# Will this change to a Trainium2 kernel pass its check?

The kernel runs 3 model parts in a row (mamba780, stable3, mt5d) on the 8 cores of one Trainium2 chip. It is written with Tile and Bass and kept as a source tree under src/, which a build step joins into one file. The check builds it, runs it in the instruction-level simulator with the race detector on, and compares the outputs with a reference. The source before the change passes.

## The change

~~~diff
--- /dev/null
+++ b/src/common/clock.py
@@ -0,0 +1,10 @@
+from src.common.arena import BF16
+COLUMNS = 256
+def warm(g, bank, count):
+    k, out = g.consts, g.arena.bank(bank)[:, :COLUMNS]
+    for _ in range(count):
+        g.nc.tensor.matmul(out, k.ident[:], k.ones32[:].bitcast(BF16), start=True, stop=True)
+    if count:
+        g.pe.up(g.nc.tensor.matmul(out, k.ident[:], k.ones32[:].bitcast(BF16), start=True, stop=True))
+        g.finished(k.ident, k.ones32, g.arena.pairs[bank // 2])
+
--- a/src/mamba780/finish.py
+++ b/src/mamba780/finish.py
@@ -2,10 +2,10 @@
 from src.common.arena import F32
 from src.mamba780 import config as c
 Act, Alu, Axis = mybir.ActivationFunctionType, mybir.AluOpType, mybir.AxisListType
-def finish(g, p):
+def finish(g, p, at):
     nc, k, pe, act, dve = g.nc, g.consts, g.pe, g.act, g.dve
     ps = g.arena.bank(0)[:, :c.OUT]
-    sq = dve.up(nc.vector.tensor_reduce(p.sq[:], p.every[:, :, c.OUT:].bitcast(F32).rearrange("p r c -> p (r c)"), Axis.X, Alu.add))
+    sq = at.arrived = dve.up(nc.vector.tensor_reduce(p.sq[:], p.every[:, :, c.OUT:].bitcast(F32).rearrange("p r c -> p (r c)"), Axis.X, Alu.add))
     nc.scalar.wait_ge(dve.sem, sq)
     log = act.up(nc.scalar.activation(p.sq_log[:], p.sq[:], Act.Ln, scale=1.0 / c.INNER, bias=k.eps5[:]))
     nc.scalar.wait_ge(act.sem, log)
--- a/src/mamba780/gate.py
+++ b/src/mamba780/gate.py
@@ -4,7 +4,7 @@
 def gate(g, p, at):
     nc, pe, act, dve = g.nc, g.pe, g.act, g.dve
     shape = [128, c.TILES, 128]
-    ps = g.arena.bank(5)[:, :c.OWN].rearrange("p (m t) -> p m t", m=c.TILES)
+    ps = g.arena.bank(3)[:, :c.OWN].rearrange("p (m t) -> p m t", m=c.TILES)
     nc.tensor.wait_ge(*at.w_z)
     for m in range(c.TILES):
         for kt in range(c.KT):
@@ -18,5 +18,5 @@
     sg = dve.up(nc.vector.scalar_tensor_tensor(p.sg[:], p.gate_tanh[:], 1.0, p.gate[:], Alu.add, Alu.mult))
     nc.vector.wait_ge(dve.sem, max(sg, at.vectors))
     at.sg = dve.up(nc.vector.tensor_tensor(p.sgo[:], p.sg[:], p.g_o.unsqueeze(2).to_broadcast(shape), Alu.mult))
-    g.finished(p.w_z, p.xt, p.gate, p.gate_tanh, p.sg, p.sgo, g.vectors.columns, p.rb, g.arena.pairs[2])
+    g.finished(p.w_z, p.xt, p.gate, p.gate_tanh, p.sg, p.sgo, g.vectors.columns, p.rb, g.arena.pairs[1])
 
--- a/src/mamba780/load.py
+++ b/src/mamba780/load.py
@@ -21,7 +21,7 @@
 def weights(g, p, ins, at, pid):
     u = ins["mamba780_w_u"].rearrange("(p k) c -> p k c", k=c.KT)
     at.w_pair = g.stream.load(p.w_pair, p.w_pair[:], u[:, :, c.INNER:])
+    at.w_z = g.stream.load(p.w_z, p.w_z[:], ins["mamba780_w_z"].rearrange("(p k) c -> p k c", k=c.KT))
     at.w_val = g.stream.load(p.w_val, p.w_val[:], u[:, :, bass.ds(pid * c.OWN, c.OWN)])
-    at.w_z = g.stream.load(p.w_z, p.w_z[:], ins["mamba780_w_z"].rearrange("(p k) c -> p k c", k=c.KT))
     at.w_o = g.stream.load(p.w_o, p.w_o[:], ins["mamba780_w_o"].rearrange("(j p) c -> p j c", p=128))
 
--- a/src/schedule.py
+++ b/src/schedule.py
@@ -2,6 +2,7 @@
 from concourse import mybir
 import concourse.bass as bass
 from src.common import consts
+from src.common.clock import warm
 from src.common.tables import EXP_TANH, LOG_EXP, switch
 from src.mamba780 import conv, decay, finish, gate, links, mix
 from src.mamba780 import load as m_load
@@ -28,48 +29,56 @@
         m_load.weights(g, m, ins, at, at.pid)
         at.rows = g.stream.vectors("rows", nc.sync, g.vectors.loads)
         g.stream.vectors("s_vectors", nc.sync, s_load.vectors(s, ins))
-        s_load.cache(g, s.k, ins["stable3_k_past"])
-        s_load.projections(g, s, ins)
+        s_load.cache(g, s.k[:3], ins["stable3_k_past"])
         switch(g, LOG_EXP)
         at.ready = consts.build(g)
         at.cleared = links.clear(g, m)
         masks.masks(g, s, at)
+        nc.tensor.wait_ge(g.pool.sem, at.ready["ones32"])
+        warm(g, 5, 14)
         conv.diagonals(g, m, at, range(3, 5), at.early, 7)
         m_norm.norm(g, m, at)
         decay.steps(g, m, at)
         switch(g, EXP_TANH)
         conv.diagonals(g, m, at, range(0, 3), at.late, 6)
         at.pair = conv.conv(g, m, at, m.w_pair, at.w_pair, (3, 2), (4, 5))
+        at.vectors = g.vectors.turn(g, at.rows, 7)
+        decay.fade(g, m, at)
+        gate.gate(g, m, at)
+        links.links(g, m, at)
         conv.skips(g, m, at)
-        decay.fade(g, m, at)
-        links.links(g, m, at)
         at.val = conv.conv(g, m, at, m.w_val, at.w_val, (0, 3), (6, 7))
         links.weighted(g, m, at)
-        at.vectors = g.vectors.turn(g, at.rows, 2)
-        gate.gate(g, m, at)
         mix.mix(g, m, at)
         mix.parts(g, m, at)
         switch(g, LOG_EXP)
     x.deal(m.every[:].bitcast(INT32), m.mine[:].bitcast(INT32), "R p S c -> S p R c")
     with g.section("turn a"):
-        turns.turn("ADADADADAD")
+        turns.turn("ADADAD", 0)
     with g.section("mamba out"):
-        finish.finish(g, m)
+        finish.finish(g, m, at)
+        nc.sync.wait_ge(g.dve.sem, at.arrived)
+        s_load.cache(g, s.k[:4], ins["stable3_k_past"], 3)
     x.gather(m.y0[:], m.y[:], "R p c -> S p R c")
     nc.gpsimd.dma_start(out=by_core(outs[0][:, :]), in_=m.y0[:])
     with g.section("turn b"):
-        turns.turn("ADADADADAD")
+        turns.turn("ADADAD", 2)
 def stable(g, m, s, t, at, x, ins, outs, turns):
     nc = g.nc
     with g.section("attention"):
         own = s_load.residual(g, s, m.y0, nc.gpsimd.partition_id())
         s_norm.stats(g, s, at, m.y0)
-        turns.turn("DA")
+        nc.sync.wait_ge(g.dve.sem, at.arrived)
+        s_load.cache(g, s.k, ins["stable3_k_past"], 4)
+        s_load.projections(g, s, ins)
+        turns.turn("DA", 2)
         s_norm.norm(g, s, at, m.y0)
-        turns.turn("ADA")
-        project.project(g, s, at, range(0, 2))
-        turns.turn("DADAD")
-        project.project(g, s, at, range(2, 5))
+        turns.turn("ADADADAD", 2)
+        project.project(g, s, at, range(0, 1))
+        turns.turn("DADA", 0)
+        project.project(g, s, at, range(1, 3))
+        turns.turn("DADA", 0)
+        project.project(g, s, at, range(3, 5))
         v_loads = s_load.cache(g, s.v[:5], ins["stable3_v_past"])
         nc.sync.wait_ge(g.pe.sem, at.h_read)
         s_load.head_weights(g, s, ins, at.pid)
@@ -77,13 +86,25 @@
         nc.sync.wait_ge(g.dve.sem, at.h)
         v_loads += s_load.cache(g, s.v, ins["stable3_v_past"], 5)
         values.clear(g, s, at)
-        project.keep_values(g, s, at)
-        project.turn(g, s, at)
+        project.turn(g, s, at, 0)
         queries.queries(g, s, at)
+        project.turn(g, s, at, 1)
+        project.product(g, s, at)
         softmax.new_scores(g, s, at)
+        scored = []
         for n in range(sc.THIRDS):
+            if n == 2:
+                scores.rows(g, s, at, 0, scored[0])
             scores.scores(g, s, at, turns, n)
-            softmax.softmax(g, s, at, n)
+            scored.append(at.scored)
+        softmax.powers(g, s, at, 0)
+        scores.rows(g, s, at, 1, scored[1])
+        softmax.weights(g, s, at, 0)
+        softmax.powers(g, s, at, 1)
+        scores.rows(g, s, at, 2, scored[2])
+        softmax.weights(g, s, at, 1)
+        softmax.powers(g, s, at, 2)
+        softmax.weights(g, s, at, 2)
         for n in range(sc.THIRDS):
             values.values(g, s, at, v_loads, n)
         values.new_weights(g, s, at)
@@ -117,9 +138,6 @@
         own_attention.scores(g, t, at)
         own_attention.mix(g, t, at)
     x.gather(every1, t.mix[:], "R p t -> S p R t")
-    with g.section("rest out"):
-        out.out(g, s, s.y_rest, s.x_rest, s.wo_rest, 2, sc.REST_OUT)
-    x.gather(t.rests[:], s.y_rest[:], "R p c -> S p R c")
     with g.section("cross attention"):
         halves = add_out.add_out(g, t, at, t.every1, t.wo, t.x, t.x1)
         t_norm.norm(g, t, at, t.x1, 1, halves)
@@ -134,6 +152,9 @@
         cross_attention.softmax(g, t, at)
         cross_attention.mix(g, t, at)
     x.gather(every2, t.cmix[:], "R p t -> S p R t")
+    with g.section("rest out"):
+        out.out(g, s, s.y_rest, s.x_rest, s.wo_rest, 2, sc.REST_OUT)
+    x.gather(t.rests[:], s.y_rest[:], "R p c -> S p R c")
     with g.section("forward"):
         halves = add_out.add_out(g, t, at, t.every2, t.wco, t.x1, t.x2)
         for half in halves:
@@ -154,7 +175,7 @@
     x.gather(t.last[:], t.y[:], "R p c -> S p R c")
     nc.sync.dma_start(out=by_core(outs[2][:, :]), in_=t.last[:])
 def run(g, m, s, t, x, ins, outs):
-    at = SimpleNamespace(pb={}, st={}, diag={})
+    at = SimpleNamespace(pb={}, st={}, diag={}, powers={})
     m.g_o = g.vectors.add(ins["mamba780_g_o"])
     t.gains = [g.vectors.add(ins["mt5d_" + name]) for name in ("g_a", "g_c", "g_m")]
     turns = keys.Keys(g, s)
--- a/src/stable3/keys.py
+++ b/src/stable3/keys.py
@@ -1,9 +1,10 @@
 from src.common.arena import BF16
+from src.common.clock import warm
 from src.stable3 import config as c
 class Keys:
     def __init__(self, g, p):
         self.g, self.p, self.count, self.free, self.turned, self.open = g, p, 0, [None, None], {}, None
-    def turn(self, engines):
+    def turn(self, engines, warm_bank=None):
         g = self.g
         nc, pe, act, dve = g.nc, g.pe, g.act, g.dve
         if self.open is not g.open:
@@ -19,6 +20,8 @@
             for i in range(8):
                 last = nc.tensor.transpose(ps[:, 128 * i:128 * i + 128], flat[:, 128 * i:128 * i + 128], g.consts.ident[:])
             done = pe.up(last)
+            if warm_bank is not None:
+                warm(g, warm_bank, 2)
             count, engine, copy = (act, nc.scalar, nc.scalar.copy) if letter == "A" else (dve, nc.vector, nc.vector.tensor_copy)
             engine.wait_ge(pe.sem, done)
             self.free[side] = self.turned[letter] = count.sem, count.up(copy(flat, ps))
--- a/src/stable3/norm.py
+++ b/src/stable3/norm.py
@@ -7,7 +7,7 @@
     x = y0[:].rearrange("p r c -> p (r c)")
     at.sin = pool.up(nc.gpsimd.tensor_scalar(p.turn[:, 1, :c.ROT], p.turn[:, 1, :c.ROT], -1.0, None, Alu.mult))
     at.gain = pool.up(nc.gpsimd.tensor_copy(p.gain[:], p.gb[:]))
-    sums = dve.up(nc.vector.tensor_reduce(p.sums[:], x.rearrange("p (i c) -> p i c", i=3), Axis.X, Alu.add))
+    sums = at.arrived = dve.up(nc.vector.tensor_reduce(p.sums[:], x.rearrange("p (i c) -> p i c", i=3), Axis.X, Alu.add))
     nc.vector.wait_ge(dve.sem, sums)
     mean = dve.up(nc.vector.scalar_tensor_tensor(p.sums[:], p.sums[:], 1.0, p.weights[:], Alu.mult, Alu.mult, accum_out=p.mean[:]))
     nc.scalar.wait_ge(dve.sem, mean)
@@ -29,7 +29,7 @@
     nc.tensor.wait_ge(dve.sem, at.h)
     nc.vector.wait_ge(pool.sem, at.gain)
     nc.scalar.wait_ge(pool.sem, at.gain)
-    for bank, tiles in ((0, range(0, 7)), (1, range(7, 13)), (5, range(13, c.KT))):
+    for bank, tiles in ((0, range(0, 6)), (1, range(6, 14)), (5, range(14, c.KT))):
         ps = g.arena.bank(bank, BF16)
         for i, kt in enumerate(tiles):
             turned = nc.tensor.transpose(ps[:, 128 * i:128 * i + 128], p.h[:, kt::c.KT], k.ident[:])
--- a/src/stable3/plan.py
+++ b/src/stable3/plan.py
@@ -17,8 +17,8 @@
             ("gb", [128, 2, c.KT], BF16), ("gain", [128, 2, c.KT], F32), ("turn", [c.B, 2, 2 * c.ROT], BF16),
             ("sums", [128, 3], F32), ("weights", [128, 3], F32), ("mean", [128, 1], F32), ("sq", [128, 2], F32), ("var", [128, 1], F32),
             ("log", [128, 1], F32), ("rstd", [128, 1], F32),
-            ("ht", [128, c.KT, c.B], BF16), ("qk", [c.B, 2, c.HEADS, c.HEAD], F32), ("swap", [c.B, 2, c.HEADS, 2, c.ROT], F32),
-            ("q", [c.B, c.OWN], BF16), ("v_new", [c.B, c.OWN], BF16), ("s_new", [c.B, c.HEADS], F32),
+            ("ht", [128, c.KT, c.B], BF16), ("qk", [c.B, 2, c.OWN], BF16), ("straight", [c.B, 2, c.HEADS, 2 * c.ROT], F32), ("swap", [c.B, 2, c.HEADS, 2, c.ROT], F32),
+            ("v_new", [c.B, c.OWN], BF16), ("s_new", [c.B, c.HEADS], F32),
             ("qt", [c.HEAD, c.B, c.HEADS], BF16), ("shift", [c.HEAD, 320], BF16),
             ("new", [128, c.THIRDS], F32), ("top", [128, c.THIRDS], F32), ("shift_by", [128, c.THIRDS], F32), ("total", [128, c.THIRDS], F32),
             ("p_new", [128, c.THIRDS], F32), ("inverse", [128, c.THIRDS], F32),
--- a/src/stable3/project.py
+++ b/src/stable3/project.py
@@ -13,35 +13,33 @@
                                     start=kt == 0, stop=kt == c.KT - 1)
     at.qkv = pe.up(last)
     g.finished(p.ht, *p.w[groups.start:groups.stop], *g.arena.pairs[1:3])
-def keep_values(g, p, at):
-    nc, pe, act = g.nc, g.pe, g.act
+def turn(g, p, at, i):
+    nc, pe, act, dve = g.nc, g.pe, g.act, g.dve
+    ps = g.arena.bank(2 + i)[:c.B, :c.OWN].rearrange("p (h e) -> p h e", h=c.HEADS)
+    out = p.qk[:, i].rearrange("p (h e) -> p h e", h=c.HEADS)
+    nc.vector.wait_ge(pe.sem, at.qkv)
+    nc.vector.wait_ge(g.pool.sem, at.sin)
+    shape = [c.B, c.HEADS, 2 * c.ROT]
+    dve.up(nc.vector.tensor_tensor(p.straight[:, i], ps[:, :, :2 * c.ROT], p.turn[:, 0, :].unsqueeze(1).to_broadcast(shape), Alu.mult))
+    for s in range(2):
+        sin = p.turn[:, 1, c.ROT * s:c.ROT * (s + 1)].unsqueeze(1).to_broadcast([c.B, c.HEADS, c.ROT])
+        crossed = dve.up(nc.vector.tensor_tensor(p.swap[:, i, :, s, :], ps[:, :, c.ROT * (1 - s):c.ROT * (2 - s)], sin, Alu.mult))
+    plain = dve.up(nc.vector.tensor_copy(out[:, :, 2 * c.ROT:], ps[:, :, 2 * c.ROT:]))
+    nc.vector.wait_ge(dve.sem, crossed)
+    at.turned = dve.up(nc.vector.tensor_tensor(out[:, :, :2 * c.ROT], p.straight[:, i], p.swap[:, i].rearrange("p h s r -> p h (s r)"), Alu.add))
+    g.finished(p.qk, p.turn, p.straight, p.swap, g.arena.pairs[1])
+def product(g, p, at):
+    nc, pe, act, dve = g.nc, g.pe, g.act, g.dve
     nc.scalar.wait_ge(pe.sem, at.qkv)
     act.up(nc.scalar.copy(p.v_new[:], g.arena.bank(4)[:c.B, :c.OWN]))
-    g.finished(p.v_new, g.arena.pairs[2])
-def turn(g, p, at):
-    nc, pe, act, dve = g.nc, g.pe, g.act, g.dve
-    both = g.arena.pairs[1][:c.B].rearrange("p (s x) -> p s x", s=2)[:, :, :c.OWN].rearrange("p s (h e) -> p s h e", h=c.HEADS)
-    nc.vector.wait_ge(pe.sem, at.qkv)
-    shape = [c.B, 2, c.HEADS, 2 * c.ROT]
-    straight = dve.up(nc.vector.tensor_tensor(p.qk[:, :, :, :2 * c.ROT], both[:, :, :, :2 * c.ROT], p.turn[:, 0, :].unsqueeze(1).unsqueeze(1).to_broadcast(shape), Alu.mult))
-    nc.vector.wait_ge(g.pool.sem, at.sin)
-    for s in range(2):
-        other = both[:, :, :, c.ROT * (1 - s):c.ROT * (2 - s)]
-        sin = p.turn[:, 1, c.ROT * s:c.ROT * (s + 1)].unsqueeze(1).unsqueeze(1).to_broadcast([c.B, 2, c.HEADS, c.ROT])
-        crossed = dve.up(nc.vector.tensor_tensor(p.swap[:, :, :, s, :], other, sin, Alu.mult))
-    plain = dve.up(nc.vector.tensor_copy(p.qk[:, :, :, 2 * c.ROT:], both[:, :, :, 2 * c.ROT:]))
-    nc.vector.wait_ge(dve.sem, crossed)
-    turned = p.qk[:, :, :, :2 * c.ROT]
-    added = dve.up(nc.vector.tensor_tensor(turned, turned, p.swap[:].rearrange("p i h s r -> p i h (s r)"), Alu.add))
-    nc.vector.wait_ge(dve.sem, added)
-    at.q = dve.up(nc.vector.tensor_copy(p.q[:], p.qk[:, 0].rearrange("p h e -> p (h e)")))
-    product = dve.up(nc.vector.tensor_tensor(p.product[:], p.qk[:, 0], p.qk[:, 1], Alu.mult))
-    nc.vector.wait_ge(dve.sem, product)
+    nc.vector.wait_ge(dve.sem, at.turned)
+    both = dve.up(nc.vector.tensor_tensor(p.product[:].rearrange("p h e -> p (h e)"), p.qk[:, 0], p.qk[:, 1], Alu.mult))
+    nc.vector.wait_ge(dve.sem, both)
     summed = dve.up(nc.vector.tensor_reduce(p.s_new[:], p.product[:], Axis.X, Alu.add))
     nc.vector.wait_ge(dve.sem, summed)
     shape = [c.B, 2, 16, 2]
     new = p.s_new[:].rearrange("p (a l) -> p a l", a=2).unsqueeze(2).to_broadcast(shape)
     for q in range(2):
         at.s_spread = dve.up(nc.vector.tensor_tensor(p.s_spread[:, q], p.by_seq[:, q].unsqueeze(1).unsqueeze(3).to_broadcast(shape), new, Alu.mult))
-    g.finished(p.qk, p.turn, p.swap, p.q, p.product, p.s_new, p.s_spread, p.by_seq, g.arena.pairs[1])
+    g.finished(p.v_new, p.qk, p.product, p.s_new, p.s_spread, p.by_seq, g.arena.pairs[2])
 
--- a/src/stable3/queries.py
+++ b/src/stable3/queries.py
@@ -3,9 +3,9 @@
 def queries(g, p, at):
     nc, k, pe, act, dve = g.nc, g.consts, g.pe, g.act, g.dve
     ps = g.arena.bank(5, BF16)[:c.HEAD, :c.HEADS * c.B]
-    nc.tensor.wait_ge(dve.sem, at.q)
+    nc.tensor.wait_ge(dve.sem, at.turned)
     for h in range(c.HEADS):
-        last = nc.tensor.transpose(ps[:, c.B * h:c.B * h + c.B], p.q[:, c.HEAD * h:c.HEAD * h + c.HEAD], k.ident[:c.B, :c.B])
+        last = nc.tensor.transpose(ps[:, c.B * h:c.B * h + c.B], p.qk[:, 0, c.HEAD * h:c.HEAD * h + c.HEAD], k.ident[:c.B, :c.B])
     done = pe.up(last)
     nc.vector.wait_ge(pe.sem, done)
     qt = dve.up(nc.vector.tensor_copy(p.qt[:], ps.rearrange("p (h b) -> p b h", h=c.HEADS)))
@@ -21,5 +21,5 @@
         engine.wait_ge(pe.sem, done)
         free[side] = count.sem, count.up(copy(p.qb[:, i].rearrange("p m x -> p (m x)"), out))
     at.qb = free
-    g.finished(p.q, p.qt, p.shift, p.qb, k.ident, g.arena.pairs[0], g.arena.pairs[2])
+    g.finished(p.qk, p.qt, p.shift, p.qb, k.ident, g.arena.pairs[0], g.arena.pairs[2])
 
--- a/src/stable3/scores.py
+++ b/src/stable3/scores.py
@@ -17,10 +17,14 @@
                                     start=(i % 8, j) == (0, 0), stop=(i % 8, j) == (7, 4), skip_group_check=True)
             done += count
     at.scored = pe.up(last)
-    nc.vector.wait_ge(pe.sem, at.scored)
+    g.finished(p.qb, *p.k[2 * n:2 * n + 2], banks)
+def rows(g, p, at, n, scored):
+    nc, pe, dve = g.nc, g.pe, g.dve
+    banks = g.arena.pairs[(1, 0, 1)[n]]
+    nc.vector.wait_ge(pe.sem, scored)
     for quarter in range(4):
         quad = slice(32 * quarter, 32 * quarter + 32)
         src = banks[quad, :].rearrange("p (i s x l) -> p x s i l", s=c.LOW, x=4, l=2)[:, quarter]
         at.st[n] = dve.up(nc.vector.transpose(p.st[quad, n, :], src))
-    g.finished(p.qb, p.st, *p.k[2 * n:2 * n + 2], banks)
+    g.finished(p.st, banks)
 
--- a/src/stable3/softmax.py
+++ b/src/stable3/softmax.py
@@ -11,8 +11,8 @@
     nc.scalar.wait_ge(pe.sem, done)
     at.new = act.up(nc.scalar.copy(p.new[:], ps))
     g.finished(p.s_spread, p.third, p.new, p.by_side, p.mask, g.arena.pairs[0])
-def softmax(g, p, at, n):
-    nc, act, dve, pool = g.nc, g.act, g.dve, g.pool
+def powers(g, p, at, n):
+    nc, act, dve = g.nc, g.act, g.dve
     one = slice(n, n + 1)
     nc.vector.wait_ge(dve.sem, max(at.st[n], at.mask))
     nc.vector.wait_ge(act.sem, at.new)
@@ -22,8 +22,12 @@
     shift = dve.up(nc.vector.tensor_scalar(p.shift_by[:, one], p.top[:, one], -c.SCALE, None, Alu.mult))
     nc.scalar.wait_ge(dve.sem, shift)
     act.up(nc.scalar.activation(p.e[:, n, :], p.st[:, n, :], Act.Exp, bias=p.shift_by[:, one], scale=c.SCALE, accum_out=p.total[:, one]))
-    powers = act.up(nc.scalar.activation(p.p_new[:, one], p.new[:, one], Act.Exp, bias=p.shift_by[:, one], scale=c.SCALE))
-    nc.vector.wait_ge(act.sem, powers)
+    at.powers[n] = act.up(nc.scalar.activation(p.p_new[:, one], p.new[:, one], Act.Exp, bias=p.shift_by[:, one], scale=c.SCALE))
+    g.finished(p.top, p.st, p.mask, p.shift_by, p.e, p.total, p.p_new, p.new)
+def weights(g, p, at, n):
+    nc, act, dve, pool = g.nc, g.act, g.dve, g.pool
+    one = slice(n, n + 1)
+    nc.vector.wait_ge(act.sem, at.powers[n])
     total = dve.up(nc.vector.tensor_tensor(p.total[:, one], p.total[:, one], p.p_new[:, one], Alu.add))
     nc.vector.wait_ge(dve.sem, total)
     inverse = dve.up(nc.vector.reciprocal(p.inverse[:, one], p.total[:, one]))
@@ -35,5 +39,5 @@
     for quarter in range(4):
         quad = slice(32 * quarter, 32 * quarter + 32)
         at.pb[n] = dve.up(nc.vector.transpose(p.pb[quad, n, :, :, 2 * quarter:2 * quarter + 2], p.p[quad, n, :].rearrange("p (s x) -> p s x", s=c.LOW)))
-    g.finished(p.top, p.st, p.mask, p.shift_by, p.e, p.total, p.p_new, p.inverse, p.p, p.pb, p.new)
+    g.finished(p.e, p.total, p.p_new, p.inverse, p.p, p.pb)
 
~~~

## Review

The change reorders loads, banks, turns and softmax steps across the kernel. Which files make up src/?

~~~text
$ wc -l src/*
    1 src/NAME
  206 src/build.py
   31 src/common/arena.py
   29 src/common/consts.py
   12 src/common/exchange.py
    9 src/common/memory.py
    6 src/common/norms.py
   33 src/common/section.py
   24 src/common/stream.py
    3 src/common/tables.py
   22 src/common/vectors.py
   33 src/main.py
   10 src/mamba780/config.py
   58 src/mamba780/conv.py
   36 src/mamba780/decay.py
   19 src/mamba780/finish.py
   21 src/mamba780/gate.py
   35 src/mamba780/links.py
   26 src/mamba780/load.py
   41 src/mamba780/mix.py
   34 src/mamba780/norm.py
   35 src/mamba780/plan.py
   21 src/mt5d/add_out.py
   13 src/mt5d/config.py
   59 src/mt5d/cross_attention.py
   50 src/mt5d/forward.py
   19 src/mt5d/load.py
   57 src/mt5d/norm.py
   60 src/mt5d/own_attention.py
   34 src/mt5d/plan.py
   12 src/mt5d/prepare.py
   44 src/mt5d/source.py
  163 src/schedule.py
   26 src/stable3/config.py
   26 src/stable3/keys.py
   36 src/stable3/load.py
   21 src/stable3/masks.py
   44 src/stable3/norm.py
   12 src/stable3/out.py
   42 src/stable3/plan.py
   46 src/stable3/project.py
   24 src/stable3/queries.py
   25 src/stable3/scores.py
   38 src/stable3/softmax.py
   48 src/stable3/values.py
 1644 total
~~~

The list shows 45 files, with section.py and stream.py under src/common. It does not show how sections order accesses. How does section.py open and close a section, and what does finished() do with its tiles?

~~~text
$ cat -n src/common/section.py | sed -n '1,33p'
1	class Count:
2	    def __init__(self, tc, name):
3	        self.sem, self.n = tc.alloc_semaphore(name), 0
4	    def up(self, instruction):
5	        instruction.then_inc(self.sem, 1)
6	        self.n += 1
7	        return self.n
8	class Program:
9	    def __init__(self, tc, arena, consts, vectors, stream):
10	        self.tc, self.nc, self.arena, self.consts, self.vectors, self.stream = tc, tc.nc, arena, consts, vectors, stream
11	        self.pe, self.act, self.dve, self.pool = (Count(tc, n) for n in ("pe", "act", "dve", "pool"))
12	        self.open = None
13	    def section(self, name):
14	        return Section(self, name)
15	    def finished(self, *tensors):
16	        for count in (self.pe, self.act, self.dve, self.pool):
17	            if count.n:
18	                self.open.done.setdefault((count.sem, count.n), []).extend(t[:] for t in tensors)
19	class Section:
20	    def __init__(self, program, name):
21	        self.program, self.done = program, {}
22	        self.guard = program.tc.tile_critical(name=name, done=self.done)
23	    def __enter__(self):
24	        p = self.program
25	        for count in (p.pe, p.act, p.dve, p.pool):
26	            count.n = 0
27	        p.open = self
28	        p.stream.enter(self.done)
29	        self.guard.__enter__()
30	        return self
31	    def __exit__(self, *error):
32	        self.program.open = None
33	        return self.guard.__exit__(*error)
~~~

Section lines 23-30 set the four counts to 0 at each entry, and finished() (lines 15-18) files tensors under the counts reached so far, in the done map of the open section. Which configuration values (OWN, HEADS, HEAD, ROT, KT, IN_TILE) do the config files set?

~~~text
$ grep -rnE '^[A-Z_, ]+ = |Regions|region|again\(|Memory|memory|vectors =|Stream\(|Arena\(|Program\(|Exchange\(' src
src/main.py:12:CORES = ("core_a", "core_b", "hbm")
src/main.py:25:        arena = Arena(nc, stack)
src/main.py:26:        g = Program(tc, arena, Consts(arena.rest), Vectors(arena.rest), Stream(tc))
src/main.py:33:        run(g, m, s, t, Exchange(cc), ins, outs)
src/stable3/config.py:1:B = 96
src/stable3/config.py:2:PAIRS = B // 2
src/stable3/config.py:3:D = 2560
src/stable3/config.py:4:INNER, REPEAT = 1536, 1024
src/stable3/config.py:5:KT = D // 128
src/stable3/config.py:6:GROUP = 4
src/stable3/config.py:7:HEADS = 4
src/stable3/config.py:8:HEAD = 80
src/stable3/config.py:9:ROT = 10
src/stable3/config.py:10:LOW = 8
src/stable3/config.py:11:ROW = HEAD * LOW
src/stable3/config.py:12:OWN = HEADS * HEAD
src/stable3/config.py:13:EPS = 1e-6
src/stable3/config.py:14:SCALE = 0.111803399
src/stable3/config.py:15:HEAD_OUT, MID_OUT, TAIL_OUT = 96, 96, 128
src/stable3/config.py:16:REST_OUT = MID_OUT + TAIL_OUT
src/stable3/config.py:17:THIRDS, IN_THIRD = 3, 16
src/stable3/config.py:18:SPAN = 32 * LOW
src/stable3/config.py:19:HIDE = -1e30
src/stable3/config.py:20:IN_TILE = 8
src/stable3/config.py:21:IN_LOAD = 4
src/stable3/config.py:22:TURNS = IN_TILE * ROW // 1024
src/stable3/config.py:23:CUTS = []
src/stable3/plan.py:5:        def take(region, name, shape, dtype):
src/stable3/plan.py:6:            tensor = region.take("s_" + name, shape, dtype)
src/stable3/plan.py:8:        keys, values, first, second, third = (x.again() for x in (r.keys, r.values, r.first, r.second, r.third))
src/stable3/plan.py:14:        take(r.first.again(), "h", [128, c.D], BF16)
src/stable3/plan.py:33:        work = r.third.again()
src/mamba780/config.py:1:D = 1536
src/mamba780/config.py:2:KT = D // 128
src/mamba780/config.py:3:OWN = 3072 // 8
src/mamba780/config.py:4:INNER = 3072
src/mamba780/config.py:5:TILES = OWN // 128
src/mamba780/config.py:6:HEADS = 6
src/mamba780/config.py:7:TAPS = 4
src/mamba780/config.py:8:OUT = D // 8
(88 lines in all)
~~~

The configuration does not show how loads are counted. How does stream.py choose queues and semaphores?

~~~text
$ cat -n src/common/stream.py | sed -n '1,24p'
1	DEPTH = 8
2	class Stream:
3	    def __init__(self, tc):
4	        self.tc, self.nc = tc, tc.nc
5	        self.ring = [tc.alloc_semaphore(f"load{i}") for i in range(DEPTH)]
6	        self.counts, self.issued, self.done = [0] * DEPTH, 0, None
7	    def enter(self, done):
8	        self.counts, self.done = [0] * DEPTH, done
9	    def load(self, tensor, out, source):
10	        slot = self.issued % DEPTH
11	        sem = self.ring[slot]
12	        if self.counts[slot]:
13	            self.nc.sync.wait_ge(sem, self.counts[slot])
14	        self.nc.sync.dma_start(out=out, in_=source).then_inc(sem, 16)
15	        self.issued += 1
16	        self.counts[slot] += 16
17	        self.done[(sem, self.counts[slot])] = [tensor[:]]
18	        return sem, self.counts[slot]
19	    def vectors(self, name, engine, loads, *sources):
20	        sem, count = self.tc.alloc_semaphore(name), 16 * len(loads)
21	        for _, out, source in loads:
22	            engine.dma_start(out=out, in_=source).then_inc(sem, 16)
23	        self.done[(sem, count)] = [t[:] for t in {id(t): t for t in [*sources, *(t for t, _, _ in loads)]}.values()]
24	        return sem, count
~~~

Stream.load rotates 8 semaphores, waits on the sync engine before reusing one within a section, and files each load in the done map of the section. How does keys.py map a letter to a tile of k, which PSUM pairs does it take, and what does it wait for?

~~~text
$ cat -n src/stable3/keys.py | sed -n '1,26p'
1	from src.common.arena import BF16
2	from src.stable3 import config as c
3	class Keys:
4	    def __init__(self, g, p):
5	        self.g, self.p, self.count, self.free, self.turned, self.open = g, p, 0, [None, None], {}, None
6	    def turn(self, engines):
7	        g = self.g
8	        nc, pe, act, dve = g.nc, g.pe, g.act, g.dve
9	        if self.open is not g.open:
10	            self.open, self.free, self.turned = g.open, [None, None], {}
11	        start = self.count // c.TURNS
12	        for letter in engines:
13	            tile, at = self.p.k[self.count // c.TURNS], self.count % c.TURNS
14	            flat = tile[:, 1024 * at:1024 * at + 1024]
15	            side = self.count % 2
16	            ps = g.arena.bank(6 + side, BF16)
17	            if self.free[side]:
18	                nc.tensor.wait_ge(*self.free[side])
19	            for i in range(8):
20	                last = nc.tensor.transpose(ps[:, 128 * i:128 * i + 128], flat[:, 128 * i:128 * i + 128], g.consts.ident[:])
21	            done = pe.up(last)
22	            count, engine, copy = (act, nc.scalar, nc.scalar.copy) if letter == "A" else (dve, nc.vector, nc.vector.tensor_copy)
23	            engine.wait_ge(pe.sem, done)
24	            self.free[side] = self.turned[letter] = count.sem, count.up(copy(flat, ps))
25	            self.count += 1
26	        g.finished(g.consts.ident, g.arena.pairs[3], *self.p.k[start:-(-self.count // c.TURNS)])
~~~

Keys.turn (lines 11-26) waits on no load. Stream.py showed no placement of the key loads. How does load.py of stable3 cut the cache into loads, and with what default arguments?

~~~text
$ cat -n src/stable3/load.py | sed -n '1,36p'
1	import concourse.bass as bass
2	from src.stable3 import config as c
3	def vectors(p, ins):
4	    def get(name):
5	        return ins["stable3_" + name]
6	    loads = [(p.gb, p.gb[:, i, :], get(name).rearrange("(p k) -> p k", k=c.KT)) for i, name in enumerate(("g_a", "b_a"))]
7	    for i, name in enumerate(("cos", "sin")):
8	        for s in range(2):
9	            loads.append((p.turn, p.turn[:, i, c.ROT * s:c.ROT * (s + 1)], get(name)[0:1, :].to_broadcast([c.B, c.ROT])))
10	    return loads
11	def projections(g, p, ins):
12	    for i, tile in enumerate(p.w):
13	        for j, name in enumerate(("w_q", "w_k", "w_v")):
14	            rows = ins["stable3_" + name].rearrange("(p k) c -> p k c", k=c.KT)[:, c.GROUP * i:c.GROUP * (i + 1), :]
15	            g.stream.load(tile, tile[:, j], rows)
16	def cache(g, tiles, source, start=0):
17	    tickets = []
18	    for first in range(c.IN_TILE * start, c.IN_TILE * len(tiles), c.IN_LOAD):
19	        tile, at = tiles[first // c.IN_TILE][:].rearrange("p (m x) -> p m x", x=c.ROW), first % c.IN_TILE
20	        rows = source[2 * first:2 * (first + c.IN_LOAD)].rearrange("(m q) h (hi lo) e -> (q h hi) m (lo e)", q=2, lo=c.LOW)
21	        tickets.append(g.stream.load(tiles[first // c.IN_TILE], tile[:, at:at + c.IN_LOAD, :], rows))
22	    return tickets
23	def head_weights(g, p, ins, pid):
24	    rows = ins["stable3_w_o"].rearrange("(k p) c -> p k c", p=c.HEAD)
25	    g.stream.load(p.wo_head, p.wo_head[:], rows[:, :, bass.ds(pid * c.HEAD_OUT, c.HEAD_OUT)])
26	def rest_weights(g, p, ins, pid):
27	    rows = ins["stable3_w_o"].rearrange("(k p) c -> p k c", p=c.HEAD)
28	    g.stream.load(p.wo_rest, p.wo_rest[:, :, :c.MID_OUT], rows[:, :, bass.ds(pid * c.MID_OUT + 768, c.MID_OUT)])
29	    g.stream.load(p.wo_rest, p.wo_rest[:, :, c.MID_OUT:], rows[:, :, bass.ds(pid * c.TAIL_OUT + c.INNER, c.TAIL_OUT)])
30	def residual(g, p, y0, pid):
31	    flat = y0[32:].rearrange("p r c -> p (r c)")
32	    return g.stream.vectors("s_own", g.nc.gpsimd, [
33	        (p.x_head, p.x_head[:], flat[:, bass.ds(pid * c.HEAD_OUT, c.HEAD_OUT)]),
34	        (p.x_rest, p.x_rest[:, :c.MID_OUT], flat[:, bass.ds(pid * c.MID_OUT + 768, c.MID_OUT)]),
35	        (p.x_rest, p.x_rest[:, c.MID_OUT:], flat[:, bass.ds(pid * c.TAIL_OUT, c.TAIL_OUT)]),
36	    ], y0)
~~~

Load.py of stable3 shows that cache() returns tickets and that projections() (lines 11-15) returns none. In the change the loads of k from tile 4 and of w stand in section attention, whose turns and project calls read them. Does project.py wait for the loads of p.w anywhere, and which banks does it write?

~~~text
$ cat -n src/stable3/project.py | sed -n '1,46p'
1	from concourse import mybir
2	from src.stable3 import config as c
3	Act, Alu, Axis = mybir.ActivationFunctionType, mybir.AluOpType, mybir.AxisListType
4	def project(g, p, at, groups):
5	    nc, pe, act, dve = g.nc, g.pe, g.act, g.dve
6	    if 0 in groups:
7	        nc.tensor.wait_ge(dve.sem, at.ht_dve)
8	        nc.tensor.wait_ge(act.sem, at.ht_act)
9	    for kt in range(c.GROUP * groups.start, c.GROUP * groups.stop):
10	        tile = p.w[kt // c.GROUP]
11	        for i in range(3):
12	            last = nc.tensor.matmul(g.arena.bank(2 + i)[:c.B, :c.OWN], p.ht[:, kt, :], tile[:, i, kt % c.GROUP, :],
13	                                    start=kt == 0, stop=kt == c.KT - 1)
14	    at.qkv = pe.up(last)
15	    g.finished(p.ht, *p.w[groups.start:groups.stop], *g.arena.pairs[1:3])
16	def keep_values(g, p, at):
17	    nc, pe, act = g.nc, g.pe, g.act
18	    nc.scalar.wait_ge(pe.sem, at.qkv)
19	    act.up(nc.scalar.copy(p.v_new[:], g.arena.bank(4)[:c.B, :c.OWN]))
20	    g.finished(p.v_new, g.arena.pairs[2])
21	def turn(g, p, at):
22	    nc, pe, act, dve = g.nc, g.pe, g.act, g.dve
23	    both = g.arena.pairs[1][:c.B].rearrange("p (s x) -> p s x", s=2)[:, :, :c.OWN].rearrange("p s (h e) -> p s h e", h=c.HEADS)
24	    nc.vector.wait_ge(pe.sem, at.qkv)
25	    shape = [c.B, 2, c.HEADS, 2 * c.ROT]
26	    straight = dve.up(nc.vector.tensor_tensor(p.qk[:, :, :, :2 * c.ROT], both[:, :, :, :2 * c.ROT], p.turn[:, 0, :].unsqueeze(1).unsqueeze(1).to_broadcast(shape), Alu.mult))
27	    nc.vector.wait_ge(g.pool.sem, at.sin)
28	    for s in range(2):
29	        other = both[:, :, :, c.ROT * (1 - s):c.ROT * (2 - s)]
30	        sin = p.turn[:, 1, c.ROT * s:c.ROT * (s + 1)].unsqueeze(1).unsqueeze(1).to_broadcast([c.B, 2, c.HEADS, c.ROT])
31	        crossed = dve.up(nc.vector.tensor_tensor(p.swap[:, :, :, s, :], other, sin, Alu.mult))
32	    plain = dve.up(nc.vector.tensor_copy(p.qk[:, :, :, 2 * c.ROT:], both[:, :, :, 2 * c.ROT:]))
33	    nc.vector.wait_ge(dve.sem, crossed)
34	    turned = p.qk[:, :, :, :2 * c.ROT]
35	    added = dve.up(nc.vector.tensor_tensor(turned, turned, p.swap[:].rearrange("p i h s r -> p i h (s r)"), Alu.add))
36	    nc.vector.wait_ge(dve.sem, added)
37	    at.q = dve.up(nc.vector.tensor_copy(p.q[:], p.qk[:, 0].rearrange("p h e -> p (h e)")))
38	    product = dve.up(nc.vector.tensor_tensor(p.product[:], p.qk[:, 0], p.qk[:, 1], Alu.mult))
39	    nc.vector.wait_ge(dve.sem, product)
40	    summed = dve.up(nc.vector.tensor_reduce(p.s_new[:], p.product[:], Axis.X, Alu.add))
41	    nc.vector.wait_ge(dve.sem, summed)
42	    shape = [c.B, 2, 16, 2]
43	    new = p.s_new[:].rearrange("p (a l) -> p a l", a=2).unsqueeze(2).to_broadcast(shape)
44	    for q in range(2):
45	        at.s_spread = dve.up(nc.vector.tensor_tensor(p.s_spread[:, q], p.by_seq[:, q].unsqueeze(1).unsqueeze(3).to_broadcast(shape), new, Alu.mult))
46	    g.finished(p.qk, p.turn, p.swap, p.q, p.product, p.s_new, p.s_spread, p.by_seq, g.arena.pairs[1])
~~~

Project.py (lines 4-15) waits for no load of p.w. So does tile_critical add waits inside a section, or only at its edges?

~~~text
$ grep -rnE critical docs
(library or docs, not printed)
~~~

The docs point to lines 118-140 of 02-tile.md. Does an access in a section get a wait for a DMA that the same section started?

~~~text
$ cat -n docs/trainium-docs/programming-models/02-tile.md | sed -n '116,175p'
(library or docs, not printed)
~~~

Lines 118, 151-153 and 169 of 02-tile.md say that, with done=, Tile holds body instructions back behind earlier work on their tensors, and holds later code that depends on how the body used a listed tile until that tile's value is reached; the order among the body's own instructions is left to the kernel. Which waits of src/ could hold the tensor engine back for loads of k tiles 4-5 and w started in section attention?

~~~text
$ grep -rnE 'wait_ge\(\*|nc\.tensor\.wait_ge|engine\.wait_ge|stream\.load|at\.qb|wait_inc' src
src/stable3/norm.py:29:    nc.tensor.wait_ge(dve.sem, at.h)
src/stable3/queries.py:6:    nc.tensor.wait_ge(dve.sem, at.q)
src/stable3/queries.py:12:    nc.tensor.wait_ge(dve.sem, qt)
src/stable3/queries.py:18:            nc.tensor.wait_ge(*free[side])
src/stable3/queries.py:21:        engine.wait_ge(pe.sem, done)
src/stable3/queries.py:23:    at.qb = free
src/stable3/values.py:16:    nc.tensor.wait_ge(dve.sem, spread)
src/stable3/values.py:26:    nc.tensor.wait_ge(dve.sem, at.pb[n])
src/stable3/values.py:30:            nc.tensor.wait_ge(*tickets[pair // c.IN_LOAD])
src/stable3/values.py:42:    nc.tensor.wait_ge(dve.sem, at.new_diag)
src/stable3/project.py:7:        nc.tensor.wait_ge(dve.sem, at.ht_dve)
src/stable3/project.py:8:        nc.tensor.wait_ge(act.sem, at.ht_act)
src/stable3/scores.py:5:    for ready in [*at.qb, *keys.turned.values()]:
src/stable3/scores.py:6:        nc.tensor.wait_ge(*ready)
src/stable3/scores.py:8:        nc.tensor.wait_ge(g.act.sem, at.new)
src/stable3/scores.py:10:        nc.tensor.wait_ge(dve.sem, at.st[0])
src/stable3/load.py:15:            g.stream.load(tile, tile[:, j], rows)
src/stable3/load.py:21:        tickets.append(g.stream.load(tiles[first // c.IN_TILE], tile[:, at:at + c.IN_LOAD, :], rows))
src/stable3/load.py:25:    g.stream.load(p.wo_head, p.wo_head[:], rows[:, :, bass.ds(pid * c.HEAD_OUT, c.HEAD_OUT)])
src/stable3/load.py:28:    g.stream.load(p.wo_rest, p.wo_rest[:, :, :c.MID_OUT], rows[:, :, bass.ds(pid * c.MID_OUT + 768, c.MID_OUT)])
src/stable3/load.py:29:    g.stream.load(p.wo_rest, p.wo_rest[:, :, c.MID_OUT:], rows[:, :, bass.ds(pid * c.TAIL_OUT + c.INNER, c.TAIL_OUT)])
src/stable3/softmax.py:8:    nc.tensor.wait_ge(dve.sem, at.s_spread)
src/stable3/softmax.py:9:    nc.tensor.wait_ge(*at.qb[0])
src/stable3/keys.py:18:                nc.tensor.wait_ge(*self.free[side])
src/stable3/keys.py:23:            engine.wait_ge(pe.sem, done)
src/mamba780/mix.py:8:    nc.tensor.wait_ge(dve.sem, at.skip)
src/mamba780/mix.py:9:    nc.tensor.wait_ge(dve.sem, at.vd)
src/mamba780/mix.py:24:    nc.tensor.wait_ge(*at.w_o)
src/mamba780/mix.py:25:    nc.tensor.wait_ge(dve.sem, at.mg)
src/mamba780/mix.py:35:    nc.tensor.wait_ge(act.sem, at.m2)
src/mamba780/norm.py:7:    nc.tensor.wait_ge(pool.sem, at.ready["ident"])
src/mamba780/norm.py:8:    nc.tensor.wait_ge(*at.x)
src/mamba780/norm.py:16:            nc.vector.wait_ge(*at.early)
src/mamba780/norm.py:19:    nc.scalar.wait_ge(*at.x)
src/mamba780/norm.py:29:    nc.tensor.wait_ge(dve.sem, diag)
src/mamba780/decay.py:7:    nc.tensor.wait_ge(dve.sem, at.xt)
src/mamba780/decay.py:30:    nc.tensor.wait_ge(dve.sem, at.adt_up)
src/mamba780/links.py:14:    nc.tensor.wait_ge(dve.sem, at.pair)
src/mamba780/links.py:25:    nc.tensor.wait_ge(dve.sem, at.val)
src/mamba780/gate.py:8:    nc.tensor.wait_ge(*at.w_z)
(82 lines in all)
~~~

The wait listing points to scores.py lines 5-10. Which pair does each third write, and which waits let the third scores overwrite the first third's banks?

~~~text
$ cat -n src/stable3/scores.py | sed -n '1,25p'
1	from src.stable3 import config as c
2	def scores(g, p, at, keys, n):
3	    nc, pe, dve = g.nc, g.pe, g.dve
4	    banks = g.arena.pairs[(1, 0, 1)[n]]
5	    for ready in [*at.qb, *keys.turned.values()]:
6	        nc.tensor.wait_ge(*ready)
7	    if n == 1:
8	        nc.tensor.wait_ge(g.act.sem, at.new)
9	    elif n == 2:
10	        nc.tensor.wait_ge(dve.sem, at.st[0])
11	    for i in range(c.IN_THIRD):
12	        pair = c.IN_THIRD * n + i
13	        tile, done = p.k[pair // c.IN_TILE], 0
14	        for j, (first, shifts) in enumerate(c.CUTS):
15	            count, chunk, col = len(shifts), 128 * (5 * (pair % c.IN_TILE) + j), 64 * i + 8 * first
16	            last = nc.tensor.matmul(banks[:, col:col + 8 * count], tile[:, chunk:chunk + 128], p.qb[:, done:done + count, pair, :],
17	                                    start=(i % 8, j) == (0, 0), stop=(i % 8, j) == (7, 4), skip_group_check=True)
18	            done += count
19	    at.scored = pe.up(last)
20	    nc.vector.wait_ge(pe.sem, at.scored)
21	    for quarter in range(4):
22	        quad = slice(32 * quarter, 32 * quarter + 32)
23	        src = banks[quad, :].rearrange("p (i s x l) -> p x s i l", s=c.LOW, x=4, l=2)[:, quarter]
24	        at.st[n] = dve.up(nc.vector.transpose(p.st[quad, n, :], src))
25	    g.finished(p.qb, p.st, *p.k[2 * n:2 * n + 2], banks)
~~~

Scores.py lines 5-10 wait for the copies of turned tiles, not for loads. Which banks does norm.py of stable3 use around the turns, and who reads them before project and warm overwrite banks 0 and 2?

~~~text
$ cat -n src/stable3/norm.py | sed -n '1,44p'
1	from concourse import mybir
2	from src.common.arena import BF16
3	from src.stable3 import config as c
4	Act, Alu, Axis = mybir.ActivationFunctionType, mybir.AluOpType, mybir.AxisListType
5	def stats(g, p, at, y0):
6	    nc, k, act, dve, pool = g.nc, g.consts, g.act, g.dve, g.pool
7	    x = y0[:].rearrange("p r c -> p (r c)")
8	    at.sin = pool.up(nc.gpsimd.tensor_scalar(p.turn[:, 1, :c.ROT], p.turn[:, 1, :c.ROT], -1.0, None, Alu.mult))
9	    at.gain = pool.up(nc.gpsimd.tensor_copy(p.gain[:], p.gb[:]))
10	    sums = dve.up(nc.vector.tensor_reduce(p.sums[:], x.rearrange("p (i c) -> p i c", i=3), Axis.X, Alu.add))
11	    nc.vector.wait_ge(dve.sem, sums)
12	    mean = dve.up(nc.vector.scalar_tensor_tensor(p.sums[:], p.sums[:], 1.0, p.weights[:], Alu.mult, Alu.mult, accum_out=p.mean[:]))
13	    nc.scalar.wait_ge(dve.sem, mean)
14	    for i, span in enumerate((slice(0, c.REPEAT), slice(c.REPEAT, c.INNER))):
15	        squares = act.up(nc.scalar.activation(p.h[:, span], x[:, span], Act.Square, bias=p.mean[:], accum_out=p.sq[:, i:i + 1]))
16	    nc.vector.wait_ge(act.sem, squares)
17	    var = dve.up(nc.vector.scalar_tensor_tensor(p.var[:], p.sq[:, 0:1], 2.0, p.sq[:, 1:2], Alu.mult, Alu.add))
18	    nc.scalar.wait_ge(dve.sem, var)
19	    log = act.up(nc.scalar.activation(p.log[:], p.var[:], Act.Ln, scale=1.0 / c.D, bias=k.eps6[:]))
20	    nc.scalar.wait_ge(act.sem, log)
21	    at.rstd = act.up(nc.scalar.activation(p.rstd[:], p.log[:], Act.Exp, scale=-0.5))
22	    g.finished(y0, p.sums, p.weights, p.mean, p.h, p.sq, p.var, p.log, p.rstd, p.turn, p.gain, p.gb, k.eps6)
23	def norm(g, p, at, y0):
24	    nc, k, pe, act, dve, pool = g.nc, g.consts, g.pe, g.act, g.dve, g.pool
25	    x = y0[:].rearrange("p r c -> p (r c)")
26	    nc.vector.wait_ge(act.sem, at.rstd)
27	    for out, cols in ((slice(0, c.INNER), slice(0, c.INNER)), (slice(c.INNER, c.D), slice(0, c.REPEAT))):
28	        at.h = dve.up(nc.vector.tensor_scalar(p.h[:, out], x[:, cols], p.mean[:], p.rstd[:], Alu.add, Alu.mult))
29	    nc.tensor.wait_ge(dve.sem, at.h)
30	    nc.vector.wait_ge(pool.sem, at.gain)
31	    nc.scalar.wait_ge(pool.sem, at.gain)
32	    for bank, tiles in ((0, range(0, 7)), (1, range(7, 13)), (5, range(13, c.KT))):
33	        ps = g.arena.bank(bank, BF16)
34	        for i, kt in enumerate(tiles):
35	            turned = nc.tensor.transpose(ps[:, 128 * i:128 * i + 128], p.h[:, kt::c.KT], k.ident[:])
36	        at.h_read = pe.up(turned)
37	        (nc.scalar if bank == 1 else nc.vector).wait_ge(pe.sem, at.h_read)
38	        for i, kt in enumerate(tiles):
39	            src, gain, bias = ps[:, 128 * i + 32:128 * i + 128], p.gain[:, 0, kt:kt + 1], p.gain[:, 1, kt:kt + 1]
40	            if bank == 1:
41	                at.ht_act = act.up(nc.scalar.activation(p.ht[:, kt, :], src, Act.Identity, scale=gain, bias=bias))
42	            else:
43	                at.ht_dve = dve.up(nc.vector.tensor_scalar(p.ht[:, kt, :], src, gain, bias, Alu.mult, Alu.add))
44	    g.finished(y0, p.mean, p.h, p.rstd, p.gain, p.ht, k.ident, g.arena.pairs[0], g.arena.pairs[2])
~~~

Norm.py lines 32-44 fill at most 8 tiles of 128 BF16 columns per bank. Vectors.turn in bank 7 and decay.fade's bank stayed unread and are open. So are the loads of k tiles 4-5 and w read in section attention without a wait?

## Verdict

1. The change moves the loads of k tiles 4-5 (cache from 4) and of w (projections) from section mamba in into section attention, which also reads them.
2. Before, loads and readers stood in different sections, so Tile ordered them through the done map (stream.py 17, 02-tile.md 153). Among the instructions of one body Tile puts no waits (02-tile.md 118, 169).
3. Now 6+6+2 turns precede turns.turn("ADADADAD", 2), which takes turns 14 to 21. TURNS is 8*640//1024 = 5, so turns 20 and 21 transpose k tile 4. Keys.turn (keys.py 17-23) waits for free banks and PE counts, not a load. Project waits for ht_dve and ht_act only (project.py 7-8); projections returns no ticket. The sync waits for at.arrived and for ring slots (stream.py 13) hold only sync, not PE. Fires: DMA writes and PE reads are unordered.
4. Closed: scores of third 2 overwrites pair 1 behind at.st[0] (scores.py 10), as rows 0 is issued first. Warm in banks 0 and 2 in attention: bank 0 follows the ht waits (project.py 7-8), and project rewrites bank 2 on PE.
5. Open: vectors.turn in bank 7 and decay.fade's bank were not read. If PE runs before the DMA lands, a bad read could be named first; a data race is likelier.

Forecast: data race.

## The check

~~~text
tile_stack_mamba780_stable3_mt5d.py: 43 modules, 1515 lines
E   concourse.bass_interp.WorkerRaceCondition: Worker process crashed during simulation: 1 (exit code 1), 2 (exit code 1), 3 (exit code 1), 4 (exit code 1), 5 (exit code 1), 6 (exit code 1), 7 (exit code 1), 8 (exit code 1)
E   Worker 1 raised bass_rust.RaceCondition: Single-core race (core 0)
E   READ(timed_kernel/s_k4_159) without proper synchronization with prior op WRITE(timed_kernel/s_k4_159) that updates load4 to 32, but this READ only waited on load4 >= 16. The prior op is SDMA packets on HWDGE queue of SP (qSPDynamicHW) engines 0,1,2,3,4,5,6,7,8,9,10,11,12,13,14,15 (#25 on engine 0).
E   Prior Instruction I-986 :  SP DMACopy wait:S[load4]>=16 out=[dt.bfloat16@timed_kernel/s_k4_159_set:[[5120, 128], [640, 4], [1, 640]]] in=[dt.bfloat16@stable3_k_past_set+2621440:[[640, 128], [81920, 4], [1, 640]]] queue=qSPDynamicHW mode=Copy oob_is_err=True cce_op=AluOpType.bypass single_packet=False ant_dge_precooked=True  update:S[load4]+=16 layer=timed_kernel
E   Current Instruction I-1176 :  PE Matmult wait:S[act]>=51 out=[dt.bfloat16@pair3_set:[[2048, 128], [1, 128]]] in=[dt.bfloat16@timed_kernel/ident_94_set:[[128, 128], [1, 128]], dt.bfloat16@timed_kernel/s_k4_159_set:[[5120, 128], [1, 128]]] start_tensor_calc=True stop_tensor_calc=True is_transpose=True tile_size=(128, 128) tile_position=(0, 0)  layer=timed_kernel
E   Prior WRITE AP: PhysicalAccessPattern(ap=[[5120, 128], [640, 4], [1, 640]], offset=0, dtype=dt.bfloat16, dynamic_ap_info=None, memref='timed_kernel/s_k4_159', memsetref='timed_kernel/s_k4_159_set', shape_register=None, bass_ap=None)
E   Current READ AP: PhysicalAccessPattern(ap=[[5120, 128], [1, 128]], offset=0, dtype=dt.bfloat16, dynamic_ap_info=None, memref='timed_kernel/s_k4_159', memsetref='timed_kernel/s_k4_159_set', shape_register=None, bass_ap=None)
E   Shadow view of prior WRITE:623
E   Shadow view of current READ:807
E   Prior Instruction Traceback:
E     File "test_sim_stack_mamba780_stable3_mt5d.py", line 1161, in test_tile_stack_mamba780_stable3_mt5d
E       _rtest()
E     File "test_sim_stack_mamba780_stable3_mt5d.py", line 867, in test_tile_stack_mamba780_stable3_mt5d
E       _ret = tile_stack_mamba780_stable3_mt5d_kernel(tc, ins, outs)
E     File "src/main.py:33, in tile_stack_mamba780_stable3_mt5d_kernel
E       schedule__run(g, m, s, t, common_exchange__Exchange(cc), ins, outs)
E     File "src/schedule.py:183, in schedule__run
E       schedule__stable(g, m, s, t, at, x, ins, outs, turns)
E     File "src/schedule.py:72, in schedule__stable
E       stable3_load__cache(g, s.k, ins["stable3_k_past"], 4)
E     File "src/stable3/load.py:21, in stable3_load__cache
E       tickets.append(g.stream.load(tiles[first // stable3_config__IN_TILE], tile[:, at:at + stable3_config__IN_LOAD, :], rows))
E     File "src/common/stream.py:14, in load
E       self.nc.sync.dma_start(out=out, in_=source).then_inc(sem, 16)
E   Current Instruction Traceback:
E     File "test_sim_stack_mamba780_stable3_mt5d.py", line 1161, in test_tile_stack_mamba780_stable3_mt5d
E       _rtest()
E     File "test_sim_stack_mamba780_stable3_mt5d.py", line 867, in test_tile_stack_mamba780_stable3_mt5d
E       _ret = tile_stack_mamba780_stable3_mt5d_kernel(tc, ins, outs)
E     File "src/main.py:33, in tile_stack_mamba780_stable3_mt5d_kernel
E       schedule__run(g, m, s, t, common_exchange__Exchange(cc), ins, outs)
E     File "src/schedule.py:183, in schedule__run
E       schedule__stable(g, m, s, t, at, x, ins, outs, turns)
E     File "src/schedule.py:76, in schedule__stable
E       turns.turn("ADADADAD", 2)
E     File "src/stable3/keys.py:21, in turn
E       last = nc.tensor.transpose(ps[:, 128 * i:128 * i + 128], flat[:, 128 * i:128 * i + 128], g.consts.ident[:])
E   caused by RuntimeError: in instruction I-1176: OpDebugInfo(OpDebugInfoData { op_name: None, tensorizer_id: None, filename: Some("tile_stack_mamba780_stable3_mt5d.py"), lineno: Some(936), bass_funcname: Some("stable3_keys__Keys.turn"), kernel_name: Some("test_tile_stack_mamba780_stable3_mt5d:timed_kernel"), 
E   (The other workers' errors are in this exception's `raised`, and on stderr.)
1 failed
~~~

## Finding the cause

The check names a read of s_k4 by PE at keys.py 21 behind load4 >= 16, while the load of schedule.py 72 raises load4 to 32. To be sure that waits for w suffice: does values.py write region third in section attention before the last reader of w?

~~~text
$ cat -n src/stable3/values.py | sed -n '1,48p'
1	from concourse import mybir
2	from src.stable3 import config as c
3	Alu = mybir.AluOpType
4	def clear(g, p, at):
5	    nc, pe, pool = g.nc, g.pe, g.pool
6	    nc.gpsimd.wait_ge(pe.sem, at.qkv)
7	    at.pb_zero = pool.up(nc.gpsimd.memset(p.pb[:], 0.0))
8	    pool.up(nc.gpsimd.memset(p.every[:, 32 * c.B:], 0.0))
9	    g.finished(p.pb, p.every)
10	def new_weights(g, p, at):
11	    nc, k, pe, dve = g.nc, g.consts, g.pe, g.dve
12	    shape = [128, c.THIRDS, 32]
13	    nc.vector.wait_ge(dve.sem, at.p_new)
14	    pairs = p.by_pair[:].rearrange("p i q -> p (i q)").unsqueeze(1).to_broadcast(shape)
15	    spread = dve.up(nc.vector.tensor_tensor(p.p_spread[:], pairs, p.p_new[:].unsqueeze(2).to_broadcast(shape), Alu.mult))
16	    nc.tensor.wait_ge(dve.sem, spread)
17	    ps = g.arena.bank(1)[:c.B, :c.HEADS]
18	    done = pe.up(nc.tensor.matmul(ps, p.p_spread[:].rearrange("p n i -> p (n i)"), p.by_head[:].rearrange("p a l -> p (a l)"), start=True, stop=True))
19	    nc.vector.wait_ge(pe.sem, done)
20	    shape = [c.B, c.HEADS, c.B]
21	    at.new_diag = dve.up(nc.vector.tensor_tensor(p.new_diag[:], k.ident32[:c.B, :c.B].unsqueeze(1).to_broadcast(shape), ps.unsqueeze(2).to_broadcast(shape), Alu.mult))
22	    g.finished(p.p_spread, p.by_pair, p.p_new, p.by_head, p.new_diag, k.ident32, g.arena.pairs[0])
23	def values(g, p, at, tickets, n):
24	    nc, pe, dve = g.nc, g.pe, g.dve
25	    mix = g.arena.bank(5)[:, :c.HEADS * c.B].rearrange("p (h b) -> p b h", h=c.HEADS)
26	    nc.tensor.wait_ge(dve.sem, at.pb[n])
27	    for i in range(c.IN_THIRD):
28	        pair = c.IN_THIRD * n + i
29	        if pair % c.IN_LOAD == 0:
30	            nc.tensor.wait_ge(*tickets[pair // c.IN_LOAD])
31	        tile = p.v[pair // c.IN_TILE]
32	        for s in range(c.LOW):
33	            first, edge = c.ROW * (pair % c.IN_TILE) + c.HEAD * s, (pair % c.IN_LOAD, s) == (c.IN_LOAD - 1, c.LOW - 1)
34	            cols = c.HEAD if edge else 128
35	            last = nc.tensor.matmul(mix[:cols, 2 * pair:2 * pair + 2, :], tile[:, first:first + cols], p.pb[:, n, s, i, :],
36	                                    start=(pair, s) == (0, 0), stop=False, skip_group_check=True)
37	    pe.up(last)
38	    g.finished(p.pb, *p.v[2 * n:2 * n + 2], g.arena.pairs[2])
39	def finish(g, p, at):
40	    nc, pe, act, dve = g.nc, g.pe, g.act, g.dve
41	    mix = g.arena.bank(5)[:c.HEAD, :c.HEADS * c.B].rearrange("p (h b) -> p h b", h=c.HEADS)
42	    nc.tensor.wait_ge(dve.sem, at.new_diag)
43	    for h in range(c.HEADS):
44	        last = nc.tensor.matmul(mix[:, h, :], p.v_new[:, c.HEAD * h:c.HEAD * h + c.HEAD], p.new_diag[:, h, :], start=False, stop=h == 3, skip_group_check=True)
45	    done = pe.up(last)
46	    nc.vector.wait_ge(pe.sem, done)
47	    dve.up(nc.vector.tensor_copy(p.mix[:], mix))
48	    g.finished(p.v_new, p.new_diag, p.mix, g.arena.pairs[2])
~~~

The check stops at k tile 4, so it does not show what else touches third. Which tiles does masks.py write in section mamba in, now that the loads of w come later, in section attention?

~~~text
$ cat -n src/stable3/masks.py | sed -n '1,21p'
1	from concourse import mybir
2	from src.stable3 import config as c
3	Alu, Axis = mybir.AluOpType, mybir.AxisListType
4	def masks(g, p, at):
5	    nc, k, dve, pool = g.nc, g.consts, g.dve, g.pool
6	    ident = k.ident32[:]
7	    nc.vector.wait_ge(pool.sem, at.ready["ident32"])
8	    for out, pattern, axis in ((p.by_seq[:], "p (n i q) -> p q i n", Axis.X), (p.third[:], "p (n i q) -> p n (i q)", Axis.X)):
9	        dve.up(nc.vector.tensor_reduce(out, ident[:c.B, :c.B].rearrange(pattern, n=c.THIRDS, q=2), axis, Alu.add))
10	    for a in range(2):
11	        one = p.by_pair[:, :, a]
12	        dve.up(nc.vector.tensor_reduce(one, ident.rearrange("p (q a i l) -> p q i a l", q=2, a=2, l=2)[:, a], Axis.XY, Alu.add))
13	        one = p.by_head[:, a, :]
14	        dve.up(nc.vector.tensor_reduce(one, ident.rearrange("p (q a i l) -> p a l q i", q=2, a=2, l=2)[:, a], Axis.XY, Alu.add))
15	    side = dve.up(nc.vector.tensor_reduce(p.by_side[:], ident.rearrange("p (x l) -> p l x", l=2), Axis.X, Alu.add))
16	    filled = pool.up(nc.gpsimd.memset(p.shift[:], 1.0))
17	    nc.gpsimd.wait_ge(pool.sem, filled)
18	    pool.up(nc.gpsimd.affine_select(p.shift[:], p.shift[:], [[1, 320]], Alu.is_equal, 0.0, base=-128, channel_multiplier=-1))
19	    pool.up(nc.gpsimd.memset(p.weights[:, :2], -2.0 / c.D))
20	    pool.up(nc.gpsimd.memset(p.weights[:, 2:], -1.0 / c.D))
21	    g.finished(p.by_seq, p.third, p.by_pair, p.by_head, p.by_side, p.shift, p.weights, k.ident32)
~~~

The check's message does not show the later readers of third. In softmax.py after the change, where is p.mask built and with which waits against the readers of w?

~~~text
$ cat -n src/stable3/softmax.py | sed -n '1,38p'
1	from concourse import mybir
2	from src.stable3 import config as c
3	Act, Alu, Axis = mybir.ActivationFunctionType, mybir.AluOpType, mybir.AxisListType
4	def new_scores(g, p, at):
5	    nc, pe, act, dve = g.nc, g.pe, g.act, g.dve
6	    at.mask = dve.up(nc.vector.tensor_scalar(p.mask[:], p.by_side[:].unsqueeze(1).unsqueeze(3).to_broadcast([128, c.LOW, 2, 16]), -c.HIDE, c.HIDE, Alu.mult, Alu.add))
7	    ps = g.arena.bank(0)[:, :c.THIRDS]
8	    nc.tensor.wait_ge(dve.sem, at.s_spread)
9	    nc.tensor.wait_ge(*at.qb[0])
10	    done = pe.up(nc.tensor.matmul(ps, p.s_spread[:].rearrange("p q a i l -> p (q a i l)"), p.third[:], start=True, stop=True))
11	    nc.scalar.wait_ge(pe.sem, done)
12	    at.new = act.up(nc.scalar.copy(p.new[:], ps))
13	    g.finished(p.s_spread, p.third, p.new, p.by_side, p.mask, g.arena.pairs[0])
14	def powers(g, p, at, n):
15	    nc, act, dve = g.nc, g.act, g.dve
16	    one = slice(n, n + 1)
17	    nc.vector.wait_ge(dve.sem, max(at.st[n], at.mask))
18	    nc.vector.wait_ge(act.sem, at.new)
19	    top = dve.up(nc.vector.tensor_tensor_reduce(p.st[:, n, :], p.st[:, n, :], p.mask[:].rearrange("p s l i -> p (s l i)"), 1.0, p.new[:, one],
20	                                                Alu.add, Alu.max, p.top[:, one]))
21	    nc.vector.wait_ge(dve.sem, top)
22	    shift = dve.up(nc.vector.tensor_scalar(p.shift_by[:, one], p.top[:, one], -c.SCALE, None, Alu.mult))
23	    nc.scalar.wait_ge(dve.sem, shift)
24	    act.up(nc.scalar.activation(p.e[:, n, :], p.st[:, n, :], Act.Exp, bias=p.shift_by[:, one], scale=c.SCALE, accum_out=p.total[:, one]))
25	    at.powers[n] = act.up(nc.scalar.activation(p.p_new[:, one], p.new[:, one], Act.Exp, bias=p.shift_by[:, one], scale=c.SCALE))
26	    g.finished(p.top, p.st, p.mask, p.shift_by, p.e, p.total, p.p_new, p.new)
27	def weights(g, p, at, n):
28	    nc, act, dve, pool = g.nc, g.act, g.dve, g.pool
29	    one = slice(n, n + 1)
30	    nc.vector.wait_ge(act.sem, at.powers[n])
31	    total = dve.up(nc.vector.tensor_tensor(p.total[:, one], p.total[:, one], p.p_new[:, one], Alu.add))
32	    nc.vector.wait_ge(dve.sem, total)
33	    inverse = dve.up(nc.vector.reciprocal(p.inverse[:, one], p.total[:, one]))
34	    nc.vector.wait_ge(dve.sem, inverse)
35	    scaled = dve.up(nc.vector.tensor_scalar(p.p[:, n, :], p.e[:, n, :], p.inverse[:, one], None, Alu.mult))
36	    at.p_new = dve.up(nc.vector.tensor_tensor(p.p_new[:, one], p.p_new[:, one], p.inverse[:, one], Alu.mult))
37	    nc.vector.wait_ge(dve.sem, scaled)
38	    nc.vector.wait_ge(pool.sem, at.pb_zero)
~~~

Masks.py writes by_seq, third, by_pair, by_head, by_side, shift and weights; plan.py puts these in rest. Softmax.py builds mask at line 6 on the vector engine, and values.clear waits for at.qkv. How do the changed keys.py lines stand, for a wait ahead of the transposes?

~~~text
$ cat -n src/stable3/keys.py | sed -n '1,29p'
1	from src.common.arena import BF16
2	from src.common.clock import warm
3	from src.stable3 import config as c
4	class Keys:
5	    def __init__(self, g, p):
6	        self.g, self.p, self.count, self.free, self.turned, self.open = g, p, 0, [None, None], {}, None
7	    def turn(self, engines, warm_bank=None):
8	        g = self.g
9	        nc, pe, act, dve = g.nc, g.pe, g.act, g.dve
10	        if self.open is not g.open:
11	            self.open, self.free, self.turned = g.open, [None, None], {}
12	        start = self.count // c.TURNS
13	        for letter in engines:
14	            tile, at = self.p.k[self.count // c.TURNS], self.count % c.TURNS
15	            flat = tile[:, 1024 * at:1024 * at + 1024]
16	            side = self.count % 2
17	            ps = g.arena.bank(6 + side, BF16)
18	            if self.free[side]:
19	                nc.tensor.wait_ge(*self.free[side])
20	            for i in range(8):
21	                last = nc.tensor.transpose(ps[:, 128 * i:128 * i + 128], flat[:, 128 * i:128 * i + 128], g.consts.ident[:])
22	            done = pe.up(last)
23	            if warm_bank is not None:
24	                warm(g, warm_bank, 2)
25	            count, engine, copy = (act, nc.scalar, nc.scalar.copy) if letter == "A" else (dve, nc.vector, nc.vector.tensor_copy)
26	            engine.wait_ge(pe.sem, done)
27	            self.free[side] = self.turned[letter] = count.sem, count.up(copy(flat, ps))
28	            self.count += 1
29	        g.finished(g.consts.ident, g.arena.pairs[3], *self.p.k[start:-(-self.count // c.TURNS)])
~~~

Masks.py, values.py and softmax.py showed no early write to third in section attention. Which lines of the changed schedule.py issue the loads of k tiles 4-5 and w and the first reads of them, so that their tickets can be kept?

~~~text
$ cat -n src/schedule.py | sed -n '60,95p'
60	        nc.sync.wait_ge(g.dve.sem, at.arrived)
61	        s_load.cache(g, s.k[:4], ins["stable3_k_past"], 3)
62	    x.gather(m.y0[:], m.y[:], "R p c -> S p R c")
63	    nc.gpsimd.dma_start(out=by_core(outs[0][:, :]), in_=m.y0[:])
64	    with g.section("turn b"):
65	        turns.turn("ADADAD", 2)
66	def stable(g, m, s, t, at, x, ins, outs, turns):
67	    nc = g.nc
68	    with g.section("attention"):
69	        own = s_load.residual(g, s, m.y0, nc.gpsimd.partition_id())
70	        s_norm.stats(g, s, at, m.y0)
71	        nc.sync.wait_ge(g.dve.sem, at.arrived)
72	        s_load.cache(g, s.k, ins["stable3_k_past"], 4)
73	        s_load.projections(g, s, ins)
74	        turns.turn("DA", 2)
75	        s_norm.norm(g, s, at, m.y0)
76	        turns.turn("ADADADAD", 2)
77	        project.project(g, s, at, range(0, 1))
78	        turns.turn("DADA", 0)
79	        project.project(g, s, at, range(1, 3))
80	        turns.turn("DADA", 0)
81	        project.project(g, s, at, range(3, 5))
82	        v_loads = s_load.cache(g, s.v[:5], ins["stable3_v_past"])
83	        nc.sync.wait_ge(g.pe.sem, at.h_read)
84	        s_load.head_weights(g, s, ins, at.pid)
85	        nc.sync.wait_ge(*own)
86	        nc.sync.wait_ge(g.dve.sem, at.h)
87	        v_loads += s_load.cache(g, s.v, ins["stable3_v_past"], 5)
88	        values.clear(g, s, at)
89	        project.turn(g, s, at, 0)
90	        queries.queries(g, s, at)
91	        project.turn(g, s, at, 1)
92	        project.product(g, s, at)
93	        softmax.new_scores(g, s, at)
94	        scored = []
95	        for n in range(sc.THIRDS):
~~~

The message covers k tile 4 only; project.py waited for no load of w before the change. In queries.py, is any tile in region third written before at.qkv, which would now meet a load of w in flight?

~~~text
$ cat -n src/stable3/queries.py | sed -n '1,25p'
1	from src.common.arena import BF16
2	from src.stable3 import config as c
3	def queries(g, p, at):
4	    nc, k, pe, act, dve = g.nc, g.consts, g.pe, g.act, g.dve
5	    ps = g.arena.bank(5, BF16)[:c.HEAD, :c.HEADS * c.B]
6	    nc.tensor.wait_ge(dve.sem, at.turned)
7	    for h in range(c.HEADS):
8	        last = nc.tensor.transpose(ps[:, c.B * h:c.B * h + c.B], p.qk[:, 0, c.HEAD * h:c.HEAD * h + c.HEAD], k.ident[:c.B, :c.B])
9	    done = pe.up(last)
10	    nc.vector.wait_ge(pe.sem, done)
11	    qt = dve.up(nc.vector.tensor_copy(p.qt[:], ps.rearrange("p (h b) -> p b h", h=c.HEADS)))
12	    nc.tensor.wait_ge(dve.sem, qt)
13	    free = [None, None]
14	    for i, d in enumerate(d for _, cut in c.CUTS for d in cut):
15	        side = i % 2
16	        out = g.arena.bank(side)[:, :c.HEADS * c.B]
17	        if free[side]:
18	            nc.tensor.wait_ge(*free[side])
19	        done = pe.up(nc.tensor.matmul(out, p.shift[:, 128 + d:256 + d], p.qt[:].rearrange("p b h -> p (b h)"), start=True, stop=True))
20	        count, engine, copy = (act, nc.scalar, nc.scalar.copy) if side else (dve, nc.vector, nc.vector.tensor_copy)
21	        engine.wait_ge(pe.sem, done)
22	        free[side] = count.sem, count.up(copy(p.qb[:, i].rearrange("p m x -> p (m x)"), out))
23	    at.qb = free
24	    g.finished(p.qk, p.qt, p.shift, p.qb, k.ident, g.arena.pairs[0], g.arena.pairs[2])
~~~

Keys.py lines 18-21 wait for a free bank but not for a load before the transposes; schedule.py line 72 drops the tickets of k, and projections, called at line 73, returns none of those of w, which lines 76-81 need; queries.py writes qb behind at.turned, so behind at.qkv. Does the check pass when PE waits for the tickets of k tiles 4-5 and of w?

The check names a read of s_k4 by PE in Keys.turn (keys.py 21, from schedule.py 76) without order after the DMA write of stream.py 14 (schedule.py 72), which takes load4 to 32 while PE had waited for 16. The change issues that load in section attention, the section that reads it. In a section Tile adds no waits among the instructions of the body, so the wait inherited from earlier sections does not cover it. Turns 20 and 21 reach tile 4, with no ticket waited for. The same holds for tile 5, and for w: schedule.py 73 loads it in that section and project waits for ht only. Before the change, k and w were loaded in section mamba in.

~~~diff
--- a/src/schedule.py
+++ b/src/schedule.py
@@ -69,8 +69,9 @@
         own = s_load.residual(g, s, m.y0, nc.gpsimd.partition_id())
         s_norm.stats(g, s, at, m.y0)
         nc.sync.wait_ge(g.dve.sem, at.arrived)
-        s_load.cache(g, s.k, ins["stable3_k_past"], 4)
-        s_load.projections(g, s, ins)
+        k_loads = s_load.cache(g, s.k, ins["stable3_k_past"], 4)
+        turns.loads = {4: k_loads[:2], 5: k_loads[2:]}
+        at.w_loads = s_load.projections(g, s, ins)
         turns.turn("DA", 2)
         s_norm.norm(g, s, at, m.y0)
         turns.turn("ADADADAD", 2)
--- a/src/stable3/keys.py
+++ b/src/stable3/keys.py
@@ -4,6 +4,7 @@
 class Keys:
     def __init__(self, g, p):
         self.g, self.p, self.count, self.free, self.turned, self.open = g, p, 0, [None, None], {}, None
+        self.loads = {}
     def turn(self, engines, warm_bank=None):
         g = self.g
         nc, pe, act, dve = g.nc, g.pe, g.act, g.dve
@@ -13,6 +14,8 @@
         for letter in engines:
             tile, at = self.p.k[self.count // c.TURNS], self.count % c.TURNS
             flat = tile[:, 1024 * at:1024 * at + 1024]
+            for ticket in self.loads.pop(self.count // c.TURNS, ()):
+                nc.tensor.wait_ge(*ticket)
             side = self.count % 2
             ps = g.arena.bank(6 + side, BF16)
             if self.free[side]:
--- a/src/stable3/load.py
+++ b/src/stable3/load.py
@@ -9,10 +9,12 @@
             loads.append((p.turn, p.turn[:, i, c.ROT * s:c.ROT * (s + 1)], get(name)[0:1, :].to_broadcast([c.B, c.ROT])))
     return loads
 def projections(g, p, ins):
+    tickets = []
     for i, tile in enumerate(p.w):
         for j, name in enumerate(("w_q", "w_k", "w_v")):
             rows = ins["stable3_" + name].rearrange("(p k) c -> p k c", k=c.KT)[:, c.GROUP * i:c.GROUP * (i + 1), :]
-            g.stream.load(tile, tile[:, j], rows)
+            tickets.append(g.stream.load(tile, tile[:, j], rows))
+    return tickets
 def cache(g, tiles, source, start=0):
     tickets = []
     for first in range(c.IN_TILE * start, c.IN_TILE * len(tiles), c.IN_LOAD):
--- a/src/stable3/project.py
+++ b/src/stable3/project.py
@@ -8,6 +8,9 @@
         nc.tensor.wait_ge(act.sem, at.ht_act)
     for kt in range(c.GROUP * groups.start, c.GROUP * groups.stop):
         tile = p.w[kt // c.GROUP]
+        if kt % c.GROUP == 0:
+            for ticket in at.w_loads[3 * (kt // c.GROUP):3 * (kt // c.GROUP) + 3]:
+                nc.tensor.wait_ge(*ticket)
         for i in range(3):
             last = nc.tensor.matmul(g.arena.bank(2 + i)[:c.B, :c.OWN], p.ht[:, kt, :], tile[:, i, kt % c.GROUP, :],
                                     start=kt == 0, stop=kt == c.KT - 1)
~~~

The check likely passes: PE waits for both loads of k tiles 4 and 5 before their first turns, and for the three loads of each w tile before its matmuls. The later copies and overwrites follow PE counts. Any remaining failure would likely lie in a section after attention, such as the moved rest out.

~~~text
tile_stack_mamba780_stable3_mt5d.py: 43 modules, 1524 lines
Relative error of output 0 in the simulator: 3.768e-03
Relative error of output 1 in the simulator: 4.822e-03
Relative error of output 2 in the simulator: 7.800e-03
1 passed
~~~

The fix was run again with one part left out at a time (lines of the changed kernel):
- src/schedule.py:72: needed; without it: E   AttributeError: 'types.SimpleNamespace' object has no attribute 'w_loads'
- src/stable3/keys.py:7: needed; without it: E   AttributeError: 'stable3_keys__Keys' object has no attribute 'loads'
- src/stable3/keys.py:16: needed; without it: E   concourse.bass_interp.WorkerRaceCondition: Worker process crashed during simulation: 1 (exit code 1), 2 (exit code 1), 3 (exit code 1), 4 (exit code 1), 5 (exit code 1), 6 (exit code 1), 7 (exit c
- src/stable3/load.py:12: needed; without it: E   NameError: name 'tickets' is not defined
- src/stable3/load.py:15: needed; without it: E   TypeError: 'NoneType' object is not subscriptable
- src/stable3/project.py:11: needed; without it: E   concourse.bass_interp.WorkerRaceCondition: Worker process crashed during simulation: 1 (exit code 1), 2 (exit code 1), 3 (exit code 1), 4 (exit code 1), 5 (exit code 1), 6 (exit code 1), 7 (exit c

## Why

The change moved the loads of k tiles 4 and 5 and of w from section mamba in to section attention, which also reads them. Between the instructions of one tc.tile_critical() body Tile inserts no waits (02-tile.md), and Keys.turn and project waited for none of these loads. The check reported a RaceCondition: PE's transpose of s_k4 had waited for load4 >= 16, while the load on SP's queue raises load4 to 32. With ticket waits in both functions the kernel passed; leaving out either function's waits brought back a WorkerRaceCondition. The runs do not isolate tile 5 or the single loads of w.

In these runs, k and w loads issued in a section before their PE readers' held without ticket waits; once the readers' section issued such loads, the kernel raced without waits on their tickets and passed with them.

Read before the verdict: src/common/section.py:1-33, src/common/stream.py:1-24, src/stable3/keys.py:1-26, src/stable3/load.py:1-36, src/stable3/project.py:1-46, docs/trainium-docs/programming-models/02-tile.md:116-175, src/stable3/scores.py:1-25, src/stable3/norm.py:1-44.
